# Will this change to a Trainium2 kernel pass its check?

The kernel runs 3 model parts in a row (pe, gru, lumina) on the 8 cores of one Trainium2 chip. It is written with Tile and Bass and kept as a source tree under src/, which a build step joins into one file. The check builds it, runs it in the instruction-level simulator with the race detector on, and compares the outputs with a reference. The source before the change passes.

## The change

~~~diff
--- a/src/common/softmax.py
+++ b/src/common/softmax.py
@@ -1,10 +1,12 @@
 from src.common.names import ACT, AXIS, P
 class Pass:
     def __init__(self, banks):
-        self.banks, self.count, self.written, self.read = banks, 0, {}, {}
+        self.banks, self.count, self.written, self.read, self.before = banks, 0, {}, {}, None
     def take(self, k):
         u = self.count
         self.count += 1
+        if u == 0 and self.before:
+            k.pe.after(*self.before)
         if u >= len(self.banks):
             k.pe.after(*self.read[u - len(self.banks)])
         return u, self.banks[u % len(self.banks)]
--- a/src/pe/attention.py
+++ b/src/pe/attention.py
@@ -63,18 +63,23 @@
     if h == 1:
         k.pool.after(k.dve, s.divided[job])
         k.x.scatter(f"mix{j}", sb.pe_mixall[:, :, own : own + each], sb.pe_mix[:, :, own : own + each])
-def begin(k, p):
+def begin(k, p, n):
     s = State()
     s.maxes = [call for job in JOBS for call in max_units(k, s, job)]
-    p.turns[1, 0].hold(k.pe)
+    for t in (0, 1):
+        p.turns[t, 1].hold(k.pe)
+    p.turns[0, 0].hold(k.pe)
     k.pe.after(k.pool, p.blank)
-    for which in range(2):
-        k.pe.after(k.act, p.raw[2, which])
+    k.pe.after(k.act, n.copied[TILES - 1])
+    early, s.max_ring = s.max_ring, softmax.Pass(BANKS_MAX[:1])
     for _ in range(4):
         s.maxes.pop(0)()
+    early.before, s.max_ring = s.max_ring.read[3], early
     return s
 def run(k, p, s):
     p.turns[2, 1].hold(k.pe)
+    for which in range(2):
+        k.pe.after(k.act, p.raw[2, which])
     tables.use(k, tables.ATTENTION)
     maxes = s.maxes
     units = [unit for job in JOBS for unit in units_of(job)]
--- a/src/pe/first.py
+++ b/src/pe/first.py
@@ -1,56 +1,105 @@
 from src.common import banks, rope, tables
 from src.pe import attention, norm, project
 from src.pe.config import CHUNKS, TILES, by_block
-PRODUCTS = {5: 0, 9: 1, 11: 2}
-ANGLES = {6: 0, 8: 1, 10: 2}
-ROTATE = {9: 0, 11: 1, 13: 2}
-IDLE = {2: 10, 3: 3, 4: 3, 5: 3, 10: 2}
+IDLE = {0: 10, 1: 3, 2: 3, 3: 3}
 def blank(k):
     nc, sb = k.nc, k.sb
     k.pool.chain(nc.gpsimd.memset(sb.pe_va[:, :, 64:192], 1.0))
     k.pool.chain(nc.gpsimd.memset(sb.pe_qa[64:128, :, :], 0.0))
     return k.pool.chain(nc.gpsimd.memset(sb.pe_ka[64:128, :, :], 1.0))
+class First:
+    def __init__(self, k, loads):
+        self.k, self.loads, self.n, self.p = k, loads, norm.Norm(), project.Chunks()
+        self.angles, self.marks, self.tables = rope.Tables(k.sb.pe_angx, project.BANK_SPARE), {}, {}
+    def stats(self, *tiles):
+        for t in tiles:
+            norm.stats(self.k, self.n, t, self.loads.x[t])
+            norm.rows(self.k, self.n, t)
+    def scale(self, t):
+        norm.scale(self.k, self.n, t)
+    def turn(self, t):
+        norm.turn(self.k, self.n, t, banks.of("tile"), project.BANK_SPARE, IDLE.get(t, 0))
+    def fold(self):
+        self.scaled, self.bias = project.fold(self.k, self.loads.qkv, self.loads.early)
+    def ready(self, i):
+        self.k.pe.after(self.k.act, self.n.copied[min(4 * i + 3, TILES - 1)])
+        self.k.pe.after(self.k.dve, self.scaled)
+    def product(self, i, which):
+        project.product(self.k, self.p, i, CHUNKS[i], which)
+    def value_product(self, i):
+        self.marks[i] = project.value_product(self.k, self.p, i, CHUNKS[i])
+    def values(self, i):
+        project.values(self.k, self.p, i, CHUNKS[i], self.marks[i], self.bias)
+    def spread(self, i):
+        sb, c = self.k.sb, CHUNKS[i]
+        self.loads.angles.done(self.k.pool)
+        self.make = self.angles.spread(self.k, [(sb.pe_angn[:, a, c[0] : c[0] + c[1]], by_block(out, c)) for a, out in enumerate((sb.pe_cosT, sb.pe_sinT))])
+    def table(self, i):
+        self.tables[i] = self.make()
+    def rotate(self, i, which, bank=None):
+        project.turn(self.k, self.p, i, CHUNKS[i], self.tables[i], which, bank)
 def run(k, loads):
-    sb = k.sb
-    n, p, marks = norm.Norm(), project.Chunks(), {}
-    angles = rope.Tables(sb.pe_angx, project.BANK_SPARE)
+    f = First(k, loads)
+    f.p.blank = blank(k)
     tables.use(k, tables.GATES)
     loads.consts.done(k.pe)
-    for t in range(TILES + 4):
-        if t < TILES:
-            norm.stats(k, n, t, loads.x[t])
-            norm.rows(k, n, t)
-        if 0 <= t - 1 < TILES:
-            norm.scale(k, n, t - 1)
-        if 0 <= t - 2 < TILES:
-            k.pe.after(k.act, angles.copied)
-            norm.turn(k, n, t - 2, banks.of("tile"), project.BANK_SPARE, IDLE.get(t, 0))
-        if t == 4:
-            scaled, bias = project.fold(k, loads.qkv, loads.early)
-        i = ANGLES.get(t)
-        if i is not None:
-            loads.angles.done(k.pool)
-            c = CHUNKS[i]
-            angles.add(k, [(sb.pe_angn[:, a, c[0] : c[0] + c[1]], by_block(out, c)) for a, out in enumerate((sb.pe_cosT, sb.pe_sinT))])
-        i = ROTATE.get(t)
-        if i is not None:
-            project.turn(k, p, i, CHUNKS[i], angles.copied, 1)
-            if i < 2:
-                project.turn(k, p, i, CHUNKS[i], angles.copied, 0)
-                project.values(k, p, i, CHUNKS[i], marks[i][2], bias)
-        i = PRODUCTS.get(t)
-        if i is not None:
-            marks[i] = project.products(k, p, i, CHUNKS[i], [(k.act, n.copied[t - 2]), (k.dve, scaled)])
-            project.raw(k, p, i, CHUNKS[i][3], marks[i])
-        if t == 8:
-            p.blank = blank(k)
-        if t == 12:
-            s = attention.begin(k, p)
-    k.norms, p.last, p.angles = n, marks[2][2], angles.copied
+    f.stats(0, 1)
+    for t in range(3):
+        f.scale(t)
+        f.turn(t)
+        f.stats(t + 2)
+    f.scale(3)
+    f.fold()
+    f.turn(3)
+    f.stats(5)
+    f.scale(4)
+    f.ready(0)
+    f.product(0, 1)
+    f.turn(4)
+    f.product(0, 0)
+    f.stats(6)
+    f.scale(5)
+    f.turn(5)
+    f.value_product(0)
+    f.stats(7)
+    f.scale(6)
+    f.turn(6)
+    f.spread(0)
+    f.stats(8)
+    f.scale(7)
+    f.turn(7)
+    f.table(0)
+    f.stats(9)
+    f.spread(1)
+    f.scale(8)
+    f.ready(1)
+    f.product(1, 1)
+    f.turn(8)
+    f.scale(9)
+    f.product(1, 0)
+    f.rotate(0, 1)
+    f.turn(9)
+    f.rotate(0, 0)
+    f.values(0)
+    f.value_product(1)
+    f.table(1)
+    f.spread(2)
+    f.rotate(1, 1)
+    f.ready(2)
+    f.product(2, 1)
+    s = attention.begin(k, f.p, f.n)
+    f.product(2, 0)
+    f.table(2)
+    f.rotate(1, 0)
+    f.values(1)
+    f.value_product(2)
+    f.rotate(2, 1)
+    p = f.p
+    k.norms, p.last, p.angles = f.n, f.marks[2], f.tables[2]
     def rest():
         k.pe.after(k.act, k.act.n)
-        project.turn(k, p, 2, CHUNKS[2], angles.copied, 0, project.BANK_SPARE)
-        project.values(k, p, 2, CHUNKS[2], marks[2][2], bias)
+        f.rotate(2, 0, project.BANK_SPARE)
+        f.values(2)
     p.rest = rest
     return p, s
 
--- a/src/pe/plan.py
+++ b/src/pe/plan.py
@@ -11,7 +11,7 @@
     ("pe_x", X_TILES, (P, 10, 1024), BF, "start", "qkv"),
     ("pe_hT", A0, (P, 8, 1280), BF, "start", "qkv"),
     ("pe_hn", W_DN + 32768, (P, 4, 1024), BF, "start", "qkv"),
-    ("pe_qb", A0 + 24576, (P, 2, 512), BF, "start", "qkv"),
+    ("pe_qb", A0 + 20736, (P, 2, 2, 512), BF, "start", "qkv"),
     ("pe_t1", A0 + 26624, (P, 2, 512), BF, "start", "qkv"),
     ("pe_t2", W_DN + 40960, (P, 2, 512), BF, "start", "qkv"),
     ("pe_cvb", A0 + 28672, (P, P), F32, "start", "qkv"),
--- a/src/pe/project.py
+++ b/src/pe/project.py
@@ -29,41 +29,34 @@
 class Chunks:
     def __init__(self):
         self.raw, self.turns, self.values = {}, {}, {}
-def products(k, s, i, chunk, ready):
+def product(k, s, i, chunk, which):
     nc, sb = k.nc, k.sb
     _, _, t0, n, _, _ = chunk
-    for line, mark in ready:
-        k.pe.after(line, mark)
-    marks = {}
-    for which, bank in ((1, BANK_K), (0, BANK_Q)):
-        ps = sb.bank(bank)[:, 0:n]
-        k.pe.after(k.act, s.raw.get((i - 1, which)))
-        for c in range(KC):
-            inst = nc.tensor.matmul(ps, lhsT=sb.w_qkv[:, which, c], rhs=sb.pe_hT[:, c, t0 : t0 + n], start=(c == 0), stop=(c == KC - 1))
-        marks[which] = k.pe.mark(inst)
+    ps = sb.bank((BANK_Q, BANK_K)[which])[:, 0:n]
+    k.pe.after(k.act, s.raw.get((i - 1, which)))
+    for c in range(KC):
+        inst = nc.tensor.matmul(ps, lhsT=sb.w_qkv[:, which, c], rhs=sb.pe_hT[:, c, t0 : t0 + n], start=(c == 0), stop=(c == KC - 1))
+    k.act.after(k.pe, k.pe.mark(inst))
+    before = s.turns.get((i - 2, which))
+    k.act.after(k.dve, before.raw if before else None)
+    s.raw[i, which] = k.act.mark(nc.scalar.activation(out=sb.pe_qb[:, i % 2, which, 0:n], in_=ps, func=ACT.Identity, bias=sb.v_cqk[:, which : which + 1], scale=1.0))
+def value_product(k, s, i, chunk):
+    nc, sb = k.nc, k.sb
+    _, _, t0, n, _, _ = chunk
     ps = sb.bank(BANK_V)[:, 0:n]
     k.pe.after(k.dve, s.values.get(i - 1))
     for t in range(n // P):
         for c in range(KC):
             at = t0 + t * P
             inst = nc.tensor.matmul(ps[:, t * P : (t + 1) * P], lhsT=sb.pe_hT[:, c, at : at + P], rhs=sb.w_qkv[:, 2, c], start=(c == 0), stop=(c == KC - 1))
-    marks[2] = k.pe.mark(inst)
-    return marks
-def raw(k, s, i, n, marks):
-    for which, bank in ((1, BANK_K), (0, BANK_Q)):
-        k.act.after(k.pe, marks[which])
-        before = s.turns.get((i - 1, which))
-        k.act.after(k.dve, before.raw if before else None)
-        s.raw[i, which] = k.act.mark(
-            k.nc.scalar.activation(out=k.sb.pe_qb[:, which, 0:n], in_=k.sb.bank(bank)[:, 0:n], func=ACT.Identity, bias=k.sb.v_cqk[:, which : which + 1], scale=1.0)
-        )
+    return k.pe.mark(inst)
 def turn(k, s, i, chunk, tables, which, bank=None):
     sb = k.sb
     _, _, t0, n, _, _ = chunk
     cols, dst = slice(t0, t0 + n), (sb.pe_qa, sb.pe_ka)[which]
     k.dve.after(k.act, tables)
     before, t1, t2 = s.turns.get((i - 1, which)), sb.pe_t1[:, which, 0:n], sb.pe_t2[:, which, 0:n]
-    mark = rope.products(k, sb.pe_qb[:, which, 0:n], (k.act, s.raw[i, which]), sb.pe_cosT[:, cols], sb.pe_sinT[:, cols], t1, t2, before.turned if before else None)
+    mark = rope.products(k, sb.pe_qb[:, i % 2, which, 0:n], (k.act, s.raw[i, which]), sb.pe_cosT[:, cols], sb.pe_sinT[:, cols], t1, t2, before.turned if before else None)
     if before:
         before.hold(k.pe)
     outs = [(slice(0, 64), dst[0:64, 0, cols], k.act), (slice(64, 128), dst[0:64, 1, cols], k.act)]
~~~

## Review

The change rewrites the order of src/pe/first.py and moves pe_qb to A0 + 20736 with twice the size. What does src/pe/plan.py place around A0 + 20736 to A0 + 24832, and for which stages?

~~~text
$ cat -n src/pe/plan.py | sed -n '1,80p'
1	from src.common.names import BF, F32, P
2	W_QKV, W_O, W_UP, W_DN, A0 = 4096, 10240, 26624, 92160, 157696
3	X_TILES = W_DN + 45056
4	DN_HEAD = 16
5	ROWS = (
6	    ("w_qkv", W_QKV, (P, 3, 8, P), BF, "start", "qkv"),
7	    ("w_o", W_O, (P, 8, 1024), BF, "start", "wo"),
8	    ("w_up", W_UP, (P, 8, 8, 512), BF, "start", "up"),
9	    ("w_dn", W_DN, (P, DN_HEAD, 1024), BF, "start", "down"),
10	    ("w_dn_tail", W_DN + DN_HEAD * 2048, (P, 32 - DN_HEAD, 1024), BF, "att", "down"),
11	    ("pe_x", X_TILES, (P, 10, 1024), BF, "start", "qkv"),
12	    ("pe_hT", A0, (P, 8, 1280), BF, "start", "qkv"),
13	    ("pe_hn", W_DN + 32768, (P, 4, 1024), BF, "start", "qkv"),
14	    ("pe_qb", A0 + 24576, (P, 2, 512), BF, "start", "qkv"),
15	    ("pe_t1", A0 + 26624, (P, 2, 512), BF, "start", "qkv"),
16	    ("pe_t2", W_DN + 40960, (P, 2, 512), BF, "start", "qkv"),
17	    ("pe_cvb", A0 + 28672, (P, P), F32, "start", "qkv"),
18	    ("pe_qa", A0 + 29184, (P, 2, 1280), BF, "start", "att"),
19	    ("pe_ka", A0 + 34304, (P, 2, 1280), BF, "start", "att"),
20	    ("pe_va", A0 + 39424, (P, 10, 256), BF, "start", "att"),
21	    ("pe_cosT", A0 + 44544, (P, 1280), BF, "start", "qkv"),
22	    ("pe_sinT", A0 + 47104, (P, 1280), BF, "start", "qkv"),
23	    ("pe_mixall", A0 + 49664, (P, 8, 160), BF, "start", "wo"),
24	    ("v_bqkv", A0 + 53504, (1, 3, P), BF, "start", "qkv"),
25	    ("pe_angn", A0 + 52224, (P, 2, 10, 32), BF, "start", "qkv"),
26	    ("pe_angx", W_DN + 43008, (P, 8, 2, 32, 2), BF, "start", "qkv"),
27	    ("pe_PT0", A0, (P, 10, 512), BF, "att", "att"),
28	    ("pe_PT1", A0 + 10240, (P, 10, 512), BF, "att", "att"),
29	    ("pe_m2", A0 + 20480, (P, 2, 4, 2), F32, "att", "att"),
30	    ("pe_m1", A0 + 20608, (P, 2, 4), BF, "att", "att"),
31	    ("pe_ln", A0 + 20672, (P, 512), F32, "att", "att"),
32	    ("pe_rl", A0 + 22720, (P, 512), F32, "att", "att"),
33	    ("pe_mix", A0 + 24768, (P, 8, 160), BF, "att", "wo"),
34	    ("pe_xo", A0 + 44544, (P, 2, 1024), BF, "att", "att"),
35	    ("pe_xT", A0 + 52224, (P, 8, 160), BF, "att", "wo"),
36	    ("pe_x2", A0, (P, 8, 160), F32, "wo", "down"),
37	    ("pe_x2b", A0 + 5120, (P, 8, 160), BF, "wo", "wo"),
38	    ("pe_c", A0 + 7680, (P, 8, 160), F32, "wo", "wo"),
39	    ("pe_sq", A0 + 12800, (P, 8, 160), BF, "wo", "wo"),
40	    ("pe_h2", A0 + 15360, (P, 8, 160), BF, "wo", "up"),
41	    ("pe_rstd", A0 + 17920, (P, 2, 160), F32, "wo", "wo"),
42	    ("pe_hid", A0 + 29184, (P, 32, 160), BF, "up", "down"),
43	    ("pe_y0", A0 + 19200, (P, 8, 160), BF, "down", "l_att"),
44	    ("pe_y0n", A0 + 21760, (P, 2, 1024), BF, "down", "l_qkv"),
45	)
~~~

The diff and the rows show pe_qb moving from A0 + 24576 to A0 + 20736, ending at A0 + 24832; pe_ln (A0 + 20672), pe_rl (A0 + 22720) and pe_mix (A0 + 24768) overlap it in the later stage att. Which of those do the maxima units and the rest of attention write, and behind which waits?

~~~text
$ cat -n src/pe/attention.py | sed -n '1,80p'
1	from src.common import banks, softmax, tables
2	from src.common.names import AXIS, P
3	from src.pe.config import CHUNKS, SCALE, TILES
4	PIECES = ((0, 640), (640, 640))
5	BANKS_MAX, BANKS_SCORE, BANKS_OUT = banks.of("max")[::2], banks.of("score"), banks.of("out")
6	JOBS = [(j, h) for j in range(len(CHUNKS)) for h in range(2)]
7	LEAD = 1
8	LATER = (1, 3)
9	class State:
10	    def __init__(self):
11	        self.max_ring, self.score_ring = softmax.Pass(BANKS_MAX), softmax.Pass(BANKS_SCORE)
12	        self.rows, self.scored, self.weighed, self.inverse, self.divided = {}, {}, {}, {}, {}
13	def max_units(k, s, job):
14	    sb, nc = k.sb, k.nc
15	    j, h = job
16	    _, _, t0, n, _, _ = CHUNKS[j]
17	    tiles = n // P
18	    def unit(t, i):
19	        k0, width = PIECES[i]
20	        softmax.max_unit(k, s.max_ring, sb.pe_qa[:, h, t0 + t * P : t0 + (t + 1) * P], sb.pe_ka[:, h], k0, width, sb.pe_m2[:, h, t, i : i + 1])
21	    def finish():
22	        m = sb.pe_m1[:, h, 0:tiles]
23	        k.dve.after(*s.max_ring.read[s.max_ring.count - 1])
24	        mark = k.dve.mark(nc.vector.reduce_max(out=m, in_=sb.pe_m2[:, h, 0:tiles], axis=AXIS.X))
25	        s.rows[job] = softmax.max_rows(k, m, mark, tiles, s.max_ring, sb.pe_qa[64:65, h, t0 : t0 + n], k.dve)
26	    return [lambda t=t, i=i: unit(t, i) for i in range(2) for t in range(tiles)] + [finish]
27	def units_of(job):
28	    tiles = 512 // CHUNKS[job[0]][3]
29	    return [(job, t, tiles) for t in range(0, TILES, tiles)]
30	def score(k, s, job, t, tiles):
31	    sb, (j, h) = k.sb, job
32	    _, _, t0, n, _, _ = CHUNKS[j]
33	    probs = (sb.pe_PT0, sb.pe_PT1)[h]
34	    if t == 0:
35	        k.pe.after(k.dve, s.rows[job])
36	    free = (k.pe, s.weighed.get((j - 1, h, t + tiles - 1)))
37	    keys = [sb.pe_ka[:, h, u * P : (u + 1) * P] for u in range(t, t + tiles)]
38	    s.scored[job, t] = softmax.score_unit(k, s.score_ring, sb.pe_qa[:, h, t0 : t0 + n], keys, n, SCALE, probs[:, t : t + tiles, 0:n], free)
39	def value(k, s, job, t, tiles):
40	    sb, (j, h) = k.sb, job
41	    n = CHUNKS[j][3]
42	    probs = (sb.pe_PT0, sb.pe_PT1)[h]
43	    if t == 0:
44	        k.pe.after(k.dve, s.divided.get((j - 1, h)))
45	    for u in range(t, t + tiles):
46	        s.weighed[j, h, u] = softmax.value_unit(k, sb.bank(BANKS_OUT[h])[:, 0:n], sb.pe_va[:, u, h * P : h * P + P], probs[:, u, 0:n], s.scored[job, t], u == 0, u == TILES - 1)
47	def invert(k, s, job):
48	    sb, (j, h) = k.sb, job
49	    n = CHUNKS[j][3]
50	    mine, sums = softmax.halves(h == 1)
51	    k.act.after(k.pe, s.weighed[j, h, TILES - 1])
52	    k.act.after(k.dve, s.divided.get((j - 1, h)))
53	    k.act.chain(softmax.log(k, sb.pe_ln[mine, 0:n], sb.bank(BANKS_OUT[h])[sums, 0:n]))
54	    s.inverse[job] = k.act.mark(softmax.inverse(k, sb.pe_rl[mine, 0:n], sb.pe_ln[mine, 0:n]))
55	def divide(k, s, job):
56	    sb, (j, h) = k.sb, job
57	    _, _, _, n, each, own = CHUNKS[j]
58	    mine = softmax.halves(h == 1)[0]
59	    src = sb.bank(BANKS_OUT[h])[mine, 0:n].rearrange("p (c w) -> p c w", w=each)
60	    rec = sb.pe_rl[mine, 0:n].rearrange("p (c w) -> p c w", w=each)
61	    k.dve.after(k.act, s.inverse[job])
62	    s.divided[job] = k.dve.mark(k.nc.vector.tensor_mul(sb.pe_mix[mine, :, own : own + each], src, rec))
63	    if h == 1:
64	        k.pool.after(k.dve, s.divided[job])
65	        k.x.scatter(f"mix{j}", sb.pe_mixall[:, :, own : own + each], sb.pe_mix[:, :, own : own + each])
66	def begin(k, p):
67	    s = State()
68	    s.maxes = [call for job in JOBS for call in max_units(k, s, job)]
69	    p.turns[1, 0].hold(k.pe)
70	    k.pe.after(k.pool, p.blank)
71	    for which in range(2):
72	        k.pe.after(k.act, p.raw[2, which])
73	    for _ in range(4):
74	        s.maxes.pop(0)()
75	    return s
76	def run(k, p, s):
77	    p.turns[2, 1].hold(k.pe)
78	    tables.use(k, tables.ATTENTION)
79	    maxes = s.maxes
80	    units = [unit for job in JOBS for unit in units_of(job)]
~~~

The placement lines in src/pe/plan.py do not show who writes the attention tiles. What do the maxima passes in src/common/softmax.py read and write, and what do take, written and read hold?

~~~text
$ cat -n src/common/softmax.py | sed -n '1,80p'
1	from src.common.names import ACT, AXIS, P
2	class Pass:
3	    def __init__(self, banks):
4	        self.banks, self.count, self.written, self.read = banks, 0, {}, {}
5	    def take(self, k):
6	        u = self.count
7	        self.count += 1
8	        if u >= len(self.banks):
9	            k.pe.after(*self.read[u - len(self.banks)])
10	        return u, self.banks[u % len(self.banks)]
11	def max_unit(k, ring, q, keys, k0, n, out):
12	    nc = k.nc
13	    u, bank = ring.take(k)
14	    ps = k.sb.bank(bank, 2)
15	    for at in range(0, n, 512):
16	        m = min(512, n - at)
17	        inst = nc.tensor.matmul(ps[:, at : at + m], lhsT=q, rhs=keys[:, k0 + at : k0 + at + m], start=True, stop=True)
18	    ring.written[u] = k.pe.mark(inst)
19	    k.dve.after(k.pe, ring.written[u])
20	    ring.read[u] = (k.dve, k.dve.mark(nc.vector.reduce_max(out=out, in_=ps[:, 0:n], axis=AXIS.X)))
21	def max_rows(k, m, mark, count, ring, q_row, copier):
22	    nc = k.nc
23	    u, bank = ring.take(k)
24	    ps = k.sb.bank(bank)[64:65, 0 : count * P]
25	    k.pe.after(k.dve, mark)
26	    for i in range(count):
27	        inst = nc.tensor.matmul(ps[:, i * P : (i + 1) * P], lhsT=m[:, i : i + 1], rhs=k.sb.k_minus[:, :], start=True, stop=True)
28	    ring.written[u] = k.pe.mark(inst)
29	    copier.after(k.pe, ring.written[u])
30	    copy = nc.scalar.copy if copier is k.act else nc.vector.tensor_copy
31	    ring.read[u] = (copier, copier.mark(copy(q_row, ps)))
32	    return ring.read[u][1]
33	def score_unit(k, ring, q, keys, n, scale, probs, probs_free):
34	    nc = k.nc
35	    u, bank = ring.take(k)
36	    ps = k.sb.bank(bank)[:, 0 : len(keys) * n].rearrange("p (t n) -> p t n", n=n)
37	    for t, tile in enumerate(keys):
38	        inst = nc.tensor.matmul(ps[:, t], lhsT=tile, rhs=q, start=True, stop=True)
39	    ring.written[u] = k.pe.mark(inst)
40	    k.act.after(k.pe, ring.written[u])
41	    k.act.after(*probs_free)
42	    ring.read[u] = (k.act, k.act.mark(nc.scalar.activation(out=probs, in_=ps, func=ACT.Exp, scale=scale)))
43	    return ring.read[u][1]
44	def value_unit(k, out, values, probs, probs_mark, first, last):
45	    k.pe.after(k.act, probs_mark)
46	    return k.pe.mark(k.nc.tensor.matmul(out, lhsT=values, rhs=probs, start=first, stop=last))
47	def halves(odd):
48	    return (slice(64, 128), slice(0, 64)) if odd else (slice(0, 64), slice(64, 128))
49	def log(k, out, sums):
50	    return k.nc.scalar.activation(out=out, in_=sums, func=ACT.Ln)
51	def inverse(k, out, logs):
52	    return k.nc.scalar.activation(out=out, in_=logs, func=ACT.Exp, scale=-1.0)
~~~

The placement lines in src/pe/plan.py do not show the projection code. What does src/pe/project.py wait on in turn, fold and values, and which banks do BANK_Q, BANK_K, BANK_V and BANK_SPARE name?

~~~text
$ cat -n src/pe/project.py | sed -n '1,80p'
1	from src.common import banks, rope
2	from src.common.names import ACT, ALU, P
3	from src.pe.config import KC
4	BANK_Q, BANK_K, BANKS_TURN, BANK_V, BANK_SPARE = (banks.of(n) for n in ("q", "k", "pair", "v", "spare"))
5	def fold(k, weights, early):
6	    nc, sb = k.nc, k.sb
7	    weights.done(k.pe)
8	    early.done(k.pe)
9	    ps, pv = sb.bank(BANK_Q), sb.bank(BANK_K)[:, 0:P]
10	    for i in range(2):
11	        for c in range(KC):
12	            nc.tensor.matmul(ps[:, i : i + 1], lhsT=sb.w_qkv[:, i, c], rhs=sb.v_ba[:, c : c + 1], start=(c == 0), stop=False)
13	        inst = nc.tensor.matmul(ps[:, i : i + 1], lhsT=sb.v_bqkv[:, i], rhs=sb.k_ones[0:1, 0:1], start=False, stop=True)
14	    qk = k.pe.mark(inst)
15	    for c in range(KC):
16	        nc.tensor.matmul(pv, lhsT=sb.v_ba[:, c : c + 1].broadcast_to([P, P]), rhs=sb.w_qkv[:, 2, c], start=(c == 0), stop=False)
17	    v = k.pe.mark(nc.tensor.matmul(pv, lhsT=sb.k_ones[0:1, :], rhs=sb.v_bqkv[:, 2], start=False, stop=True))
18	    early.done(k.dve)
19	    gains = k.dve.mark(nc.vector.tensor_copy(sb.v_gaf[:, :], sb.v_ga[:, :]))
20	    k.dve.after(k.pe, qk)
21	    nc.vector.tensor_copy(sb.v_cqk[:, :], ps[:, 0:2])
22	    k.act.after(k.pe, v)
23	    bias = k.act.mark(nc.scalar.copy(sb.pe_cvb[:, :], pv))
24	    k.dve.after(k.pe, v)
25	    k.dve.after(k.dve, gains)
26	    for c in range(KC):
27	        inst = nc.vector.tensor_scalar_mul(sb.w_qkv[:, :, c], sb.w_qkv[:, :, c], sb.v_gaf[:, c : c + 1])
28	    return k.dve.mark(inst), bias
29	class Chunks:
30	    def __init__(self):
31	        self.raw, self.turns, self.values = {}, {}, {}
32	def products(k, s, i, chunk, ready):
33	    nc, sb = k.nc, k.sb
34	    _, _, t0, n, _, _ = chunk
35	    for line, mark in ready:
36	        k.pe.after(line, mark)
37	    marks = {}
38	    for which, bank in ((1, BANK_K), (0, BANK_Q)):
39	        ps = sb.bank(bank)[:, 0:n]
40	        k.pe.after(k.act, s.raw.get((i - 1, which)))
41	        for c in range(KC):
42	            inst = nc.tensor.matmul(ps, lhsT=sb.w_qkv[:, which, c], rhs=sb.pe_hT[:, c, t0 : t0 + n], start=(c == 0), stop=(c == KC - 1))
43	        marks[which] = k.pe.mark(inst)
44	    ps = sb.bank(BANK_V)[:, 0:n]
45	    k.pe.after(k.dve, s.values.get(i - 1))
46	    for t in range(n // P):
47	        for c in range(KC):
48	            at = t0 + t * P
49	            inst = nc.tensor.matmul(ps[:, t * P : (t + 1) * P], lhsT=sb.pe_hT[:, c, at : at + P], rhs=sb.w_qkv[:, 2, c], start=(c == 0), stop=(c == KC - 1))
50	    marks[2] = k.pe.mark(inst)
51	    return marks
52	def raw(k, s, i, n, marks):
53	    for which, bank in ((1, BANK_K), (0, BANK_Q)):
54	        k.act.after(k.pe, marks[which])
55	        before = s.turns.get((i - 1, which))
56	        k.act.after(k.dve, before.raw if before else None)
57	        s.raw[i, which] = k.act.mark(
58	            k.nc.scalar.activation(out=k.sb.pe_qb[:, which, 0:n], in_=k.sb.bank(bank)[:, 0:n], func=ACT.Identity, bias=k.sb.v_cqk[:, which : which + 1], scale=1.0)
59	        )
60	def turn(k, s, i, chunk, tables, which, bank=None):
61	    sb = k.sb
62	    _, _, t0, n, _, _ = chunk
63	    cols, dst = slice(t0, t0 + n), (sb.pe_qa, sb.pe_ka)[which]
64	    k.dve.after(k.act, tables)
65	    before, t1, t2 = s.turns.get((i - 1, which)), sb.pe_t1[:, which, 0:n], sb.pe_t2[:, which, 0:n]
66	    mark = rope.products(k, sb.pe_qb[:, which, 0:n], (k.act, s.raw[i, which]), sb.pe_cosT[:, cols], sb.pe_sinT[:, cols], t1, t2, before.turned if before else None)
67	    if before:
68	        before.hold(k.pe)
69	    outs = [(slice(0, 64), dst[0:64, 0, cols], k.act), (slice(64, 128), dst[0:64, 1, cols], k.act)]
70	    s.turns[i, which] = rope.add(k, mark, BANKS_TURN[which] if bank is None else bank, n, t1, t2, outs)
71	def values(k, s, i, chunk, mark, bias):
72	    nc, sb = k.nc, k.sb
73	    _, _, t0, n, _, _ = chunk
74	    ps = sb.bank(BANK_V)[:, 0:n].rearrange("p (t f) -> p t f", f=P)
75	    a, tiles = t0 // P, n // P
76	    k.dve.after(k.pe, mark)
77	    k.dve.after(k.act, bias)
78	    for h, at in ((0, 0), (1, 192)):
79	        add = sb.pe_cvb[:, 64 * h : 64 * h + 64].unsqueeze(1).broadcast_to([P, tiles, 64])
80	        inst = nc.vector.tensor_tensor(out=sb.pe_va[:, a : a + tiles, at : at + 64], in0=ps[:, :, 64 * h : 64 * h + 64], in1=add, op=ALU.add)
~~~

The printed lines show max_unit writing a bank pair through ring.take and pe_m2 only, with pe_ln and pe_rl written by ACT in invert and pe_mix by DVE in divide. What wait in src/pe/norm.py orders stats, scale, turn and their tiles, and what is copied?

~~~text
$ cat -n src/pe/norm.py | sed -n '1,80p'
1	from src.common import consts
2	from src.common.warm import warm
3	from src.common.names import ALU
4	from src.pe.config import CHUNKS, EPS, KC
5	class Norm:
6	    def __init__(self):
7	        self.stats, self.roots, self.rows, self.turned, self.copied = {}, {}, {}, {}, {}
8	def stats(k, s, t, x_batch):
9	    nc, sb, slot = k.nc, k.sb, t % 3
10	    x = sb.pe_x[:, t]
11	    x_batch.done(k.dve)
12	    nc.vector.bn_stats(sb.v_st[:, slot, 0], x[:, 0:512])
13	    m = k.dve.mark(nc.vector.bn_stats(sb.v_st[:, slot, 1], x[:, 512:1024]))
14	    k.dve.after(k.dve, m)
15	    s.stats[t] = k.dve.mark(nc.vector.bn_aggr(sb.v_mv[:, slot], sb.v_st[:, slot].rearrange("p a b -> p (a b)")))
16	def rows(k, s, t):
17	    nc, sb, slot = k.nc, k.sb, t % 3
18	    rs = sb.v_rs[:, slot : slot + 1]
19	    k.pool.after(k.dve, s.stats[t])
20	    k.pool.chain(nc.gpsimd.tensor_scalar_add(rs, sb.v_mv[:, slot, 1:2], EPS))
21	    s.roots[t] = k.pool.mark(consts.inverse_root(k, rs, 1))
22	def scale(k, s, t):
23	    nc, sb, slot = k.nc, k.sb, t % 3
24	    k.dve.after(k.pool, s.roots[t])
25	    k.dve.after(k.dve, s.stats[t])
26	    k.dve.after(k.pe, s.turned.get(t - 4))
27	    s.rows[t] = k.dve.mark(
28	        nc.vector.tensor_scalar(out=sb.pe_hn[:, t % 4], in0=sb.pe_x[:, t], scalar1=sb.v_mv[:, slot, 0:1], scalar2=sb.v_rs[:, slot : slot + 1], op0=ALU.subtract, op1=ALU.mult)
29	    )
30	def turn(k, s, t, banks, spare, idle):
31	    nc, sb, bank = k.nc, k.sb, banks[t % 2]
32	    ps = sb.bank_bf(bank).rearrange("p (k t) -> p k t", k=KC)
33	    warm(k, spare, idle)
34	    k.pe.after(k.dve, s.rows[t])
35	    k.pe.after(k.act, s.copied.get(t - 2))
36	    for c in range(KC):
37	        inst = nc.tensor.transpose(ps[:, c], sb.pe_hn[:, t % 4, c:1024:KC], sb.k_ident[:, :])
38	    s.turned[t] = k.pe.mark(inst)
39	    first, blocks, at, n, _, _ = CHUNKS[min(t // 4, 2)]
40	    dst = sb.pe_hT[:, :, at : at + n].rearrange("p k (c i b) -> p k i c b", c=8, i=blocks)[:, :, t - first]
41	    k.act.after(k.pe, s.turned[t])
42	    s.copied[t] = k.act.mark(nc.scalar.copy(dst, ps.rearrange("p k (c b) -> p k c b", b=16)))
~~~

The lines of src/common/softmax.py show a take that waits on read[u - len(banks)] and nothing else. What do Tables.spread, Tables.add, products, add, hold, raw and turned do in src/common/rope.py, on which engines and banks?

~~~text
$ cat -n src/common/rope.py | sed -n '1,80p'
1	from src.common.names import P
2	class Tables:
3	    def __init__(self, wide, bank):
4	        self.wide, self.bank, self.turned, self.copied = wide, bank, 0, 0
5	    def add(self, k, jobs):
6	        self.spread(k, jobs)()
7	    def spread(self, k, jobs):
8	        nc, sb = k.nc, k.sb
9	        k.pool.after(k.pe, self.turned)
10	        for i, (angles, _) in enumerate(jobs):
11	            n = angles.shape[1]
12	            for h in range(2):
13	                src = angles.unsqueeze(3).broadcast_to([P, n, 32, 2])
14	                spread = k.pool.mark(nc.gpsimd.tensor_copy(self.wide[:, 4 * i : 4 * i + n, h], src))
15	        return lambda: self.turn(k, jobs, spread)
16	    def turn(self, k, jobs, spread):
17	        nc, sb = k.nc, k.sb
18	        k.pe.after(k.pool, spread)
19	        k.pe.after(k.act, self.copied)
20	        ps = sb.bank_bf(self.bank)
21	        for i, (angles, _) in enumerate(jobs):
22	            for t in range(angles.shape[1]):
23	                src = self.wide[:, 4 * i + t].rearrange("p h i two -> p (h i two)")
24	                inst = nc.tensor.transpose(ps[:, (4 * i + t) * P : (4 * i + t + 1) * P], src, sb.k_ident[:, :])
25	        self.turned = k.pe.mark(inst)
26	        k.act.after(k.pe, self.turned)
27	        for i, (angles, out) in enumerate(jobs):
28	            cols = ps[:, 4 * i * P : (4 * i + angles.shape[1]) * P]
29	            self.copied = k.act.mark(nc.scalar.copy(out, cols.rearrange("p (t c b) -> p t c b", c=8, b=16)))
30	        return self.copied
31	class Turn:
32	    def __init__(self, raw, turned, read):
33	        self.raw, self.turned, self.read = raw, turned, read
34	    def hold(self, line):
35	        for pair in self.read:
36	            line.after(*pair)
37	def products(k, raw, raw_mark, cos, sin, t1, t2, free):
38	    k.dve.after(*raw_mark)
39	    k.dve.after(k.pe, free)
40	    k.nc.vector.tensor_mul(t1, raw, cos)
41	    return k.dve.mark(k.nc.vector.tensor_mul(t2, raw, sin))
42	def add(k, mark, bank, n, t1, t2, outs):
43	    nc, sb = k.nc, k.sb
44	    ps = sb.bank(bank)[:, 0:n]
45	    k.pe.after(k.dve, mark)
46	    nc.tensor.matmul(ps, lhsT=sb.k_ident[:, :], rhs=t1, start=True, stop=False)
47	    turned = k.pe.mark(nc.tensor.matmul(ps, lhsT=sb.k_turn[:, :], rhs=t2, start=False, stop=True))
48	    read = []
49	    for rows, dst, line in outs:
50	        line.after(k.pe, turned)
51	        read.append((line, line.mark((nc.scalar.copy if line is k.act else nc.vector.tensor_copy)(dst, ps[rows]))))
52	    return Turn(mark, turned, read)
~~~

The lines of src/pe/project.py name banks by q, k, pair, v and spare but do not show their numbers. Which PSUM banks does src/common/banks.py give to q, k, pair, v, spare, tile, max, score and out?

~~~text
$ cat -n src/common/banks.py | sed -n '1,60p'
1	from src.common.stages import STAGES
2	ROWS = (
3	    ("tile", (0, 1), "start", "qkv", ()),
4	    ("q", (2,), "start", "qkv", ()),
5	    ("k", (3,), "start", "qkv", ()),
6	    ("pair", (4, 5), "start", "qkv", ()),
7	    ("v", (6,), "start", "qkv", ()),
8	    ("spare", (7,), "start", "qkv", ()),
9	    ("max", (0, 1, 2, 3), "qkv", "att", ("tile", "q", "k")),
10	    ("score", (4, 5), "att", "att", ()),
11	    ("out", (6, 7), "att", "att", ()),
12	    ("own", (2, 3), "wo", "wo", ()),
13	    ("wo", (0, 1, 2, 3), "wo", "wo", ("own",)),
14	    ("norm", (4, 5), "wo", "wo", ()),
15	    ("mod", (7,), "wo", "up", ()),
16	    ("warm_wo", (6,), "wo", "wo", ()),
17	    ("up", (0, 1, 2, 3, 6, 7, 4, 5), "up", "up", ("mod",)),
18	    ("down", (0, 1, 2, 3), "down", "down", ()),
19	    ("rows0", (4, 7), "gru_out", "gru_out", ()),
20	    ("gate_rx", (0, 1), "gru", "gru", ()),
21	    ("gate_z", (2, 3), "gru", "gru", ()),
22	    ("gate_h", (4,), "gru", "gru", ()),
23	    ("state", (5, 6), "down", "gru", ()),
24	    ("warm_gru", (7,), "gru", "gru", ()),
25	    ("shift", (7, 3), "gru", "gru", ("gate_z", "warm_gru")),
26	    ("angles", (1,), "gru", "gru", ("gate_rx",)),
27	    ("late", (1, 3), "gru", "gru_out", ("gate_rx", "gate_z", "shift", "angles")),
28	    ("norm_x", (0, 2), "gru_out", "l_in", ()),
29	    ("rows1_late", (5,), "gru_out", "l_in", ()),
30	    ("warm_in", (3,), "l_in", "l_in", ()),
31	    ("pack", (0, 1, 2), "l_qkv", "l_qkv", ()),
32	    ("mean", (3, 4, 5), "l_qkv", "l_qkv", ()),
33	    ("l_v", (6, 7), "l_qkv", "l_qkv", ()),
34	    ("l_score", (0, 1, 2), "l_att", "l_att", ()),
35	    ("l_max", (3, 4, 5), "l_att", "l_att", ()),
36	    ("l_out", (3, 4, 5), "l_att", "l_att", ("l_max",)),
37	    ("l_row", (6, 7), "l_att", "l_att", ()),
38	    ("warm_att", (7,), "l_att", "l_att", ("l_row",)),
39	    ("early", (7,), "l_att", "l_att", ("l_row", "warm_att")),
40	    ("part", (0, 1, 2, 6), "l_wo", "l_wo", ()),
41	    ("sum", (7, 0), "l_wo", "l_wo", ("part",)),
42	    ("rows1_early", (2,), "l_wo", "l_wo", ("part",)),
43	    ("l_norm", (3, 4), "l_wo", "l_wo", ()),
44	    ("warm_wo2", (5,), "l_wo", "l_wo", ()),
45	    ("gate", (0, 2), "l_ff", "l_ff", ()),
46	    ("gated", (1, 6), "l_ff", "l_ff", ()),
47	    ("part2", (3, 4, 5, 7), "l_down", "l_down", ()),
48	    ("sum2", (0, 6), "l_down", "l_down", ()),
49	    ("rows2", (1, 2), "l_down", "l_down", ()),
50	)
51	def checked(rows):
52	    stage, table = STAGES.index, {}
53	    for i, (name, banks, first, last, _) in enumerate(rows):
54	        for other, others, a, b, _ in rows[:i]:
55	            meet = stage(first) <= stage(b) and stage(a) <= stage(last) and set(banks) & set(others)
56	            assert not meet or other in rows[i][4], (other, name)
57	        table[name] = banks
58	    return table
59	TABLE = checked(ROWS)
60	def of(name):
~~~

The lines of src/pe/attention.py end at 80 with run unfinished. What follows in run after the hold of turns[2, 1], and where do rest and the remaining maxima stand?

~~~text
$ cat -n src/pe/attention.py | sed -n '76,130p'
76	def run(k, p, s):
77	    p.turns[2, 1].hold(k.pe)
78	    tables.use(k, tables.ATTENTION)
79	    maxes = s.maxes
80	    units = [unit for job in JOBS for unit in units_of(job)]
81	    later = {}
82	    for _ in range(9 - 4):
83	        maxes.pop(0)()
84	    p.rest()
85	    for _ in range(LEAD):
86	        maxes.pop(0)()
87	    for i in range(len(units) + 2 + LATER[-1]):
88	        if i < len(units):
89	            score(k, s, *units[i])
90	        if maxes:
91	            maxes.pop(0)()
92	        if 2 <= i < len(units) + 2:
93	            job, t, tiles = units[i - 2]
94	            k.pe.after(k.dve, p.values[2] if t + tiles > 8 else None)
95	            value(k, s, job, t, tiles)
96	            if t + tiles == TILES:
97	                later[i + LATER[0]] = lambda job=job: invert(k, s, job)
98	                later[i + LATER[1]] = lambda job=job: divide(k, s, job)
99	        if i in later:
100	            later[i]()
101	    return s
~~~

The lines read so far use CHUNKS, TILES, by_block and k.pe.after without showing them. Where in src/ are the definitions of after, mark, chain, hold, the Line class, CHUNKS, TILES and by_block?

~~~text
$ grep -rnE 'def (after|mark|chain|hold|done|by_block|bank|of)\(|^class |CHUNKS =|TILES =|TILES, |KC =' src
src/main.py:11:class Kern:
src/pe/first.py:3:from src.pe.config import CHUNKS, TILES, by_block
src/pe/norm.py:5:class Norm:
src/pe/config.py:3:KC = WIDTH // P
src/pe/config.py:4:TILES = TOKENS // P
src/pe/config.py:8:CHUNKS = ((0, 4, 0, 512, 64, 0), (4, 4, 512, 512, 64, 64), (8, 2, 1024, 256, 32, 128))
src/pe/config.py:9:def by_block(ap, chunk):
src/pe/layer.py:10:class Loads:
src/pe/mlp.py:49:class RowsOf:
src/pe/project.py:29:class Chunks:
src/pe/plan.py:3:X_TILES = W_DN + 45056
src/pe/plan.py:11:    ("pe_x", X_TILES, (P, 10, 1024), BF, "start", "qkv"),
src/pe/attention.py:9:class State:
src/pe/attention.py:29:    return [(job, t, tiles) for t in range(0, TILES, tiles)]
src/gru/config.py:3:KC = 6
src/gru/output.py:4:class Output:
src/gru/layer.py:16:class Entry:
src/gru/layer.py:35:class Early:
src/gru/steps.py:8:class Steps:
src/common/arena.py:16:class Arena:
src/common/arena.py:31:    def bank(self, first, count=1):
src/common/banks.py:60:def of(name):
src/common/lines.py:1:class Line:
src/common/lines.py:7:    def mark(self, inst):
src/common/lines.py:11:    def chain(self, inst):
src/common/lines.py:15:    def after(self, line, value):
src/common/lines.py:19:class Batch:
src/common/lines.py:26:    def done(self, line):
src/common/stream.py:2:class Stream:
src/common/results.py:2:class Rows:
src/common/rope.py:2:class Tables:
src/common/rope.py:31:class Turn:
src/common/rope.py:34:    def hold(self, line):
src/common/exchange.py:1:class Exchange:
src/common/softmax.py:2:class Pass:
src/build.py:43:class Module:
src/lumina/config.py:5:TILES = TOKENS // P
src/lumina/layer.py:8:class Angles:
src/lumina/fold.py:6:class Fold:
src/lumina/attention.py:4:from src.lumina.config import HEADS, SCALE, TILES, TOKENS
(41 lines in all)
~~~

The grep placed Line in src/common/lines.py at line 1. How do mark, chain, after and Batch.done count and wait?

~~~text
$ cat -n src/common/lines.py | sed -n '1,40p'
1	class Line:
2	    def __init__(self, tc, engine, name):
3	        self.e, self.name = engine, name
4	        self.sem = tc.alloc_semaphore(f"line_{name}")
5	        self.n = 0
6	        self.seen = {}
7	    def mark(self, inst):
8	        inst.then_inc(self.sem, 1)
9	        self.n += 1
10	        return self.n
11	    def chain(self, inst):
12	        value = self.mark(inst)
13	        self.after(self, value)
14	        return value
15	    def after(self, line, value):
16	        if value and self.seen.get(line.name, 0) < value:
17	            self.e.wait_ge(line.sem, value)
18	            self.seen[line.name] = value
19	class Batch:
20	    def __init__(self, tc, name):
21	        self.name, self.sem, self.n = name, tc.alloc_semaphore(f"batch_{name}"), 0
22	    def load(self, engine, out, in_):
23	        engine.dma_start(out=out, in_=in_).then_inc(self.sem, 16)
24	        self.n += 16
25	        return self
26	    def done(self, line):
27	        if line.seen.get(self.name, 0) < self.n:
28	            line.e.wait_ge(self.sem, self.n)
29	            line.seen[self.name] = self.n
~~~

The lines of src/pe/project.py stop at 80 inside values. Does the end of values mark on DVE and set s.values[i], the mark that the product into bank 6 waits for?

~~~text
$ cat -n src/pe/project.py | sed -n '71,90p'
71	def values(k, s, i, chunk, mark, bias):
72	    nc, sb = k.nc, k.sb
73	    _, _, t0, n, _, _ = chunk
74	    ps = sb.bank(BANK_V)[:, 0:n].rearrange("p (t f) -> p t f", f=P)
75	    a, tiles = t0 // P, n // P
76	    k.dve.after(k.pe, mark)
77	    k.dve.after(k.act, bias)
78	    for h, at in ((0, 0), (1, 192)):
79	        add = sb.pe_cvb[:, 64 * h : 64 * h + 64].unsqueeze(1).broadcast_to([P, tiles, 64])
80	        inst = nc.vector.tensor_tensor(out=sb.pe_va[:, a : a + tiles, at : at + 64], in0=ps[:, :, 64 * h : 64 * h + 64], in1=add, op=ALU.add)
81	    s.values[i] = k.dve.mark(inst)
~~~

src/pe/norm.py imports warm from src.common.warm and calls it in turn with the spare bank 7 before the transposes. What does warm write and read, and does a count of 0 do anything?

~~~text
$ cat -n src/common/warm.py | sed -n '1,20p'
1	def warm(k, bank, count):
2	    rhs = k.sb.k_mats[:, :, :].rearrange("p a b -> p (a b)")
3	    for _ in range(count):
4	        k.nc.tensor.matmul(k.sb.bank(bank), lhsT=k.sb.k_ident[:, :], rhs=rhs, start=True, stop=True)
~~~

The blank fills are chained, and spreads are each marked before PE waits on the last mark. Hazards considered: pe_qb bytes, bank 0, banks 2 and 3, bank 7, lost waits. Does the changed kernel pass the check?

## Verdict

1. The change reorders the start, doubles and moves pe_qb, and begins four maxima early on one bank pair.
2. Bytes: pe_qb spans A0 + 20736 to A0 + 24832. pe_hT ends at A0 + 20480, pe_m1 at A0 + 20624, pe_t1 starts at A0 + 26624. pe_ln, pe_rl and pe_mix are stage att; their writers follow PE's matmul in rotate(2, 0), which waits for the DVE reads.
3. Reuse of pe_qb: chunk 2 takes slot 0; ACT waits for turns[0, which].raw, and both rotations of chunk 0 come first.
4. Early maxima, the heaviest risk: formerly PE waited for raw[2, which] before using banks 0 to 3. Now the ring has banks 0 and 1, guarded by copied[9]; each unit after the first waits for the previous DVE read. The restored ring waits for read[3]; run waits for raw[2, which] before banks 2 and 3.
5. Operands: keys 0 to 640 need chunks 0 and 1, held by turns[0, 1] and turns[1, 1]; queries by turns[0, 0]; the fills by p.blank. The keys of chunk 2 and the queries of chunk 1 follow turns[2, 1], whose ACT marks come after turns[1, 0].
6. Banks: ready(0) waits for copied[3], issued after the bias copy from bank 3. Warm products precede the first table in bank 7; later tables wait for copied. Values guard bank 6.
7. Norm slots: scale(t - 3) precedes stats(t), and turn(t - 4) precedes scale(t).
8. Each wait names an earlier mark, so no cycle arises. It likely passes.

Forecast: passes.

## The check

~~~text
tile_stack_pe_gru_lumina.py: 47 modules, 2032 lines
Relative error of output 0 in the simulator: 2.944e-03
Relative error of output 1 in the simulator: 4.073e-03
Relative error of output 2 in the simulator: 4.553e-03
1 passed
~~~

## What the pass rests on

The run passed, with relative errors 2.944e-03, 4.073e-03 and 4.553e-03, which answers whether the changed kernel passes. The early maxima rest on the ring of one pair, banks 0 and 1, since raw[2, which] is no longer waited for in begin. Does the check report a conflict when that ring also holds banks 2 and 3?

The ring BANKS_MAX[:1] keeps the four early maxima in banks 0 and 1. With the full ring, unit 1 writes 640 columns of F32, which are bank 2 and the first 128 columns of bank 3. ACT still reads bank 3 for raw[2, 1], the newest ACT mark at that point. The ACT marks for which begin makes PE wait (turns[0, 1], turns[1, 1], turns[0, 0] and copied[9]) are all earlier, so nothing orders the PE write after that read.

~~~diff
--- a/src/pe/attention.py
+++ b/src/pe/attention.py
@@ -71,7 +71,7 @@
     p.turns[0, 0].hold(k.pe)
     k.pe.after(k.pool, p.blank)
     k.pe.after(k.act, n.copied[TILES - 1])
-    early, s.max_ring = s.max_ring, softmax.Pass(BANKS_MAX[:1])
+    early, s.max_ring = s.max_ring, softmax.Pass(BANKS_MAX)
     for _ in range(4):
         s.maxes.pop(0)()
     early.before, s.max_ring = s.max_ring.read[3], early
~~~

A data race: the race detector likely reports the PE matmul of an early maxima unit against the ACT activation that reads bank 3 for raw[2, 1], as a RaceCondition or a PSUM bank conflict.

~~~text
tile_stack_pe_gru_lumina.py: 47 modules, 2032 lines
E   concourse.bass_interp.WorkerRaceCondition: Worker process crashed during simulation: 1 (exit code 1), 2 (exit code 1), 3 (exit code 1), 4 (exit code 1), 5 (exit code 1), 6 (exit code 1), 7 (exit code 1), 8 (exit code 1)
E   Worker 1 raised bass_rust.PsumBankConflict: PSUM bank conflict (core 0): PE WRITE(psum_banks) and the earlier Activation READ(psum_banks) both use PSUM bank 3, partitions 0-31, and nothing orders them: the earlier instruction is Activation instruction #36 and engine PE is only synchronized with Activation instructions through #35. Two engines may not access one 2048-byte PSUM bank within the same 32-partition quadrant at the same time, reads included and whether or not their bytes overlap (here partitions 0-127 on Activation and 0-127 on PE): the bank is one single-ported RAM per partition and the hardware does not arbitrate. On trn2 the NEFF runs to completion and NRT reports TRAINIUM_NC_ERROR_TYPE_PSUM_COLLISION (NRT_EXEC_COMPLETED_WITH_ERR, code 1004), a colliding read can return corrupted data and a colliding Activation or DVE write is mostly dropped; measured for every pairing of a PE write, an Activation read or write and a DVE read or write in one block, clean across quadrants and across banks. Order the two with a semaphore wait, or put them on different banks. (neuron-cc
E   Prior Instruction I-796 : ACT Activation wait:S[line_dve]>=33 out=[dt.bfloat16@timed_kernel/pe_qb_125_set+512:[[2048, 128], [1, 256]]] in=[dt.float32@psum_banks_set+1536:[[4096, 128], [1, 256]], dt.float32@timed_kernel/v_cqk_113_set+1:[[2, 128], [1, 1]], 1, 0] func=ActivationFunctionType.Identity  update:S[line_act]++1 layer=timed_kernel
E   Current Instruction I-804 :  PE Matmult out=[dt.float32@psum_banks_set+1536:[[4096, 128], [1, 128]]] in=[dt.bfloat16@timed_kernel/pe_ka_130_set+512:[[2560, 128], [1, 128]], dt.bfloat16@timed_kernel/pe_qa_129_set+128:[[2560, 128], [1, 128]]] start_tensor_calc=True stop_tensor_calc=True tile_size=(128, 128) tile_position=(0, 0)  update:S[line_pe]++1 layer=timed_kernel
E   Prior READ AP: PhysicalAccessPattern(ap=[[4096, 128], [1, 256]], offset=1536, dtype=dt.float32, dynamic_ap_info=None, memref='psum_banks', memsetref='psum_banks_set', shape_register=None, bass_ap=None)
E   Current WRITE AP: PhysicalAccessPattern(ap=[[4096, 128], [1, 128]], offset=1536, dtype=dt.float32, dynamic_ap_info=None, memref='psum_banks', memsetref='psum_banks_set', shape_register=None, bass_ap=None)
E   Prior Instruction Traceback:
E     File "test_sim_stack_pe_gru_lumina.py", line 1161, in test_tile_stack_pe_gru_lumina
E       _rtest()
E     File "test_sim_stack_pe_gru_lumina.py", line 867, in test_tile_stack_pe_gru_lumina
E       _ret = tile_stack_pe_gru_lumina_kernel(tc, ins, outs)
E     File "src/main.py:36, in tile_stack_pe_gru_lumina_kernel
E       schedule__run(k)
E     File "src/schedule.py:15, in schedule__run
E       schedule__stages(k)
E     File "src/schedule.py:20, in schedule__stages
E       y, entry, angles = pe_layer__run(k)
E     File "src/pe/layer.py:31, in pe_layer__run
E       projected, s = pe_first__run(k, loads)
E     File "src/pe/first.py:89, in pe_first__run
E       f.product(2, 1)
E     File "src/pe/first.py:28, in product
E       pe_project__product(self.k, self.p, i, pe_config__CHUNKS[i], which)
E     File "src/pe/project.py:42, in pe_project__product
E       s.raw[i, which] = k.act.mark(nc.scalar.activation(out=sb.pe_qb[:, i % 2, which, 0:n], in_=ps, func=common_names__ACT.Identity, bias=sb.v_cqk[:, which : which + 1], scale=1.0))
E   Current Instruction Traceback:
E     File "test_sim_stack_pe_gru_lumina.py", line 1161, in test_tile_stack_pe_gru_lumina
E       _rtest()
E     File "test_sim_stack_pe_gru_lumina.py", line 867, in test_tile_stack_pe_gru_lumina
E       _ret = tile_stack_pe_gru_lumina_kernel(tc, ins, outs)
E     File "src/main.py:36, in tile_stack_pe_gru_lumina_kernel
E       schedule__run(k)
E     File "src/schedule.py:15, in schedule__run
E       schedule__stages(k)
E     File "src/schedule.py:20, in schedule__stages
E       y, entry, angles = pe_layer__run(k)
E     File "src/pe/layer.py:31, in pe_layer__run
E       projected, s = pe_first__run(k, loads)
E     File "src/pe/first.py:90, in pe_first__run
E       s = pe_attention__begin(k, f.p, f.n)
...
E       common_softmax__max_unit(k, s.max_ring, sb.pe_qa[:, h, t0 + t * common_names__P : t0 + (t + 1) * common_names__P], sb.pe_ka[:, h], k0, width, sb.pe_m2[:, h, t, i : i + 1])
E     File "src/common/softmax.py:19, in common_softmax__max_unit
E       inst = nc.tensor.matmul(ps[:, at : at + m], lhsT=q, rhs=keys[:, k0 + at : k0 + at + m], start=True, stop=True)
E   (The other workers' errors are in this exception's `raised`, and on stderr.)
1 failed
~~~

## Why

In src/pe/attention.py, begin runs the first four maxima on softmax.Pass(BANKS_MAX[:1]), the pair of banks 0 and 1. PE has by then waited for copied[9], the ACT copy of the last transposed tile. The call naming raw[2, which], whose ACT reads are in banks 2 and 3, moves to run, behind the hold of turns[2, 1], whose ACT marks are later still. The changed kernel passed. With only the ring in begin widened, the check raised PsumBankConflict on bank 3: ACT's read was Activation instruction #36, and PE was synchronized only through #35. The new pe_qb place, the wait for read[3] and the other reordering were not tested separately. In these runs, the first four maxima held where PE had waited for an ACT mark covering the last earlier ACT read of their banks, and failed where that wait stopped one instruction short.

Read before the verdict: src/pe/plan.py:1-80, src/pe/attention.py:1-80, src/common/softmax.py:1-80, src/pe/project.py:1-80, src/pe/norm.py:1-80, src/common/rope.py:1-80, src/common/banks.py:1-60, src/pe/attention.py:76-130, src/common/lines.py:1-40, src/pe/project.py:71-90, src/common/warm.py:1-20.
